# Will this change to a Trainium2 kernel pass its check?

The kernel runs 3 model parts in a row (internlm, longf, tinymoe) on the 8 cores of one Trainium2 chip. It is written with Tile and Bass and kept as a source tree under src/, which a build step joins into one file. The check builds it, runs it in the instruction-level simulator with the race detector on, and compares the outputs with a reference. The source before the change passes.

## The change

~~~diff
--- a/src/common/memory.py
+++ b/src/common/memory.py
@@ -4,7 +4,8 @@
 X_OWN = WEIGHTS2 + 23_040
 Y_ALL = X_OWN + 2560
 PARTS = Y_ALL + 8192
-BIASES = PARTS + 6144 + 1024
+FIRST = PARTS + 6144
+BIASES = FIRST + 4096
 WORK = BIASES + 1792
 WORK_END = END
 EARLY = C
--- a/src/internlm/attention.py
+++ b/src/internlm/attention.py
@@ -4,6 +4,7 @@
 from src.common.types import BF16, F32, P
 from src.internlm.config import HEAD, QUERIES, SCALE, TILES
 BANK_TILES = 4
+LATER = (0, TILES - 1)
 def score(k, plan, i, g):
     ring = k.pairs if i < BANK_TILES else k.wide
     out = ring.take("score", [P, i + 1, P], F32)
@@ -13,28 +14,29 @@
         k.nc.tensor.matmul(out[:, first:last, :], lhsT=query, rhs=keys[:, first:last, :], start=True, stop=last <= i)
     chain(k.nc, out[:, i, :], [(k.consts.ident[:], k.consts.upto[:])], start=False)
     return out
+def score_heads(k, plan, i):
+    plan.scores[i] = [score(k, plan, i, g)[:].rearrange("t j r -> t (j r)") for g in range(QUERIES)]
 def begin_weights(k, plan, i):
-    scores = [score(k, plan, i, g)[:].rearrange("t j r -> t (j r)") for g in range(QUERIES)]
     tiles = plan.weighted[i] = [plan.weights.take() for _ in range(QUERIES)]
     flat = [t[:].rearrange("t j r -> t (j r)")[:, : (i + 1) * P] for t in tiles]
     plan.scored[i] = flat, plan.small.take()[:]
-    exponents(k.nc, flat, scores, SCALE, plan.scored[i][1])
+    exponents(k.nc, flat, plan.scores[i], SCALE, plan.scored[i][1])
 def end_weights(k, plan, i):
     normalize(k.nc, *plan.scored[i])
 def weigh(k, plan, i):
+    score_heads(k, plan, i)
     begin_weights(k, plan, i)
     end_weights(k, plan, i)
-def flip_weights(k, plan, i):
+def flip_weights(k, plan, i, engines=("dve", "act")):
     count = i + 1
     turned = plan.weightsT.take()
-    turns = k.pairs if count == TILES else k.turns
-    for g, engine in enumerate(("dve", "act")):
-        bank = turns.take("turn", [P, count, P], BF16)
+    for g, engine in enumerate(engines):
+        bank = (k.flips if i in LATER else k.turns).take("turn", [P, count, P], BF16)
         flip(k.nc, bank, [plan.weighted[i][g][:, j, :] for j in range(count)], k.consts.ident)
         copy(k.nc, engine, turned[:, :count, g, :], bank[:])
     plan.weighted[i] = turned
 def mix_values(k, link, plan, i):
-    out = (k.sums if i == TILES - 1 else k.mixes).take("mix", [HEAD, QUERIES, P], F32)
+    out = (k.sums if i in LATER else k.mixes).take("mix", [HEAD, QUERIES, P], F32)
     chain(k.nc, out[:], [(plan.v[:, j, :], plan.weighted[i][:, j]) for j in range(i + 1)])
     mix = plan.mix.take()
     copy(k.nc, "act", mix[:], out[:])
--- a/src/internlm/loads.py
+++ b/src/internlm/loads.py
@@ -2,10 +2,10 @@
 from src.common.types import P
 from src.internlm.config import ANGLE_PARTS, CHUNKS, QUERIES, STEPS, TILES, WEIGHTS
 from src.internlm.tokens import far_columns, near_columns
-def projection_loads(k, plan, c):
+def projection_loads(k, plan, c, weights):
     size = STEPS // CHUNKS
-    for (name, _), tile in zip(WEIGHTS, plan.w[c]):
-        src = k.ins[f"internlm_{name}"][:, :].rearrange("(p s) n -> p s n", s=STEPS)
+    for w in weights:
+        tile, src = plan.w[c][w], k.ins[f"internlm_{WEIGHTS[w][0]}"][:, :].rearrange("(p s) n -> p s n", s=STEPS)
         yield Load(tile, tile[:], src[:, c * size : (c + 1) * size, :])
 def angle_loads(k, plan, part):
     rows = slice(ANGLE_PARTS[part][0] * P, (ANGLE_PARTS[part][-1] + 1) * P)
@@ -15,11 +15,13 @@
     x = [Load(plan.x[i], plan.x[i][:], k.ins["internlm_x"][i * P : (i + 1) * P, :]) for i in range(TILES)]
     yield Load(plan.gain_row, plan.gain_row[:], k.ins["internlm_g_a"][:].unsqueeze(0), "scalar")
     yield x[0]
-    yield from projection_loads(k, plan, 0)
+    yield from projection_loads(k, plan, 0, (1, 2))
     yield x[1]
+    yield from projection_loads(k, plan, 1, (1, 2))
     yield from angle_loads(k, plan, 0)
-    yield from projection_loads(k, plan, 1)
     yield x[2]
+    yield from projection_loads(k, plan, 0, (0,))
+    yield from projection_loads(k, plan, 1, (0,))
     yield from angle_loads(k, plan, 1)
     yield from x[3:]
 def output_loads(k, plan, core):
--- a/src/internlm/plan.py
+++ b/src/internlm/plan.py
@@ -1,5 +1,5 @@
 from src.common.arena import A, B, C, D, Ring
-from src.common.memory import GATHERED, WORK, WORK_END, X_OWN, Y_ALL
+from src.common.memory import FIRST, GATHERED, WORK, WORK_END, X_OWN, Y_ALL
 from src.common.types import BF16, CORES, F32, P
 from src.internlm.config import ANGLE_PARTS, CHUNKS, FAR_COLUMNS, HEAD, NEAR_COLUMNS, PACK, QUERIES, STEPS, TILES, TURNED, WEIGHTS, WIDTH
 class Plan:
@@ -7,13 +7,13 @@
         a = k.arena
         tiles = range(TILES)
         self.x = [a.sbuf("x", [P, WIDTH], BF16, C + 4096 * i, "load-attn1") for i in tiles]
-        size, at, self.w = STEPS // CHUNKS, C + 20_480, []
-        for c in range(CHUNKS):
-            self.w.append([])
-            for name, width in WEIGHTS:
-                self.w[c].append(a.sbuf(name, [P, size, width], BF16, at, "load-attn1"))
-                at += size * width * 2
+        s, self.w = k.area(C + 20_480, C + 36_864), [[None] * len(WEIGHTS) for _ in range(CHUNKS)]
+        for w in (1, 2, 0):
+            for c in range(CHUNKS):
+                name, width = WEIGHTS[w]
+                self.w[c][w] = s.take(name, [P, STEPS // CHUNKS, width], BF16, "load-attn1" if w else "load-attn2")
         self.xT = Ring(a, "xT", [P, STEPS, P], BF16, D, 2, "attn1")
+        self.first_xT = a.sbuf("first_xT", [P, STEPS, P], BF16, FIRST, "attn1-attn2")
         self.mix_all = [a.sbuf("mix_all", [P, CORES, QUERIES, P], BF16, GATHERED + 4096 * i, "load-proj1") for i in tiles]
         s = k.area(D + 28_672, D + 36_864)
         self.w_near = s.take("w_near", [P, CORES, QUERIES, NEAR_COLUMNS], BF16, "load-proj1")
@@ -37,6 +37,7 @@
         ]
         self.root = s.take("root", [P, TILES], F32, "load-attn1")
         self.mean_square = s.take("mean_square", [P, TILES], F32, "load-attn1")
+        self.squares = s.take("squares", [P, 2], F32, "load-attn1")
         self.raw = s.ring("raw", [P, TURNED, HEAD], BF16, 1, "attn1")
         self.qk = s.ring("qk", [P, TURNED, HEAD], BF16, 1, "attn1")
         self.part = s.ring("part", [P, 2, TURNED, HEAD], BF16, 1, "attn1")
@@ -46,7 +47,8 @@
         self.weightsT = s.ring("weightsT", [P, TILES, QUERIES, P], BF16, 1, "attn1")
         self.small = s.ring("small", [P, 4, QUERIES], F32, 4, "attn1")
         self.mix = s.ring("mix", [P, QUERIES, P], BF16, 3, "attn1")
-        self.scaled, self.flipped, self.projected, self.heads, self.scored, self.weighted = {}, {}, {}, {}, {}, {}
+        self.scaled, self.flipped, self.projected, self.raws, self.heads = {}, {}, {}, {}, {}
+        self.scores, self.scored, self.weighted = {}, {}, {}
     def angles_of(self, i):
         part = next(n for n, tiles in enumerate(ANGLE_PARTS) if i in tiles)
         return [t[:, i - ANGLE_PARTS[part][0], :] for t in self.angles[part]]
--- a/src/internlm/qkv.py
+++ b/src/internlm/qkv.py
@@ -1,37 +1,45 @@
 from src.common.evac import copy, scaled
 from src.common.pe import flip
 from src.common.types import ALU, BF16, F32, P
-from src.internlm.config import CHUNKS, HEAD, QKV, STEPS, TURNED
-def project(k, plan, i, steps):
-    if steps[0] == 0:
-        plan.projected[i] = k.heads.take("qkv", [P, QKV], F32)
-    out, xT, size = plan.projected[i], plan.flipped[i], STEPS // CHUNKS
-    for s in steps:
-        at = 0
-        for tile in plan.w[s // size]:
-            width = tile.shape[-1]
-            start, stop = (s, at) == (0, 0), s == STEPS - 1 and at + width == QKV
-            rhs = tile[:, s % size, :]
-            k.nc.tensor.matmul(out[:, at : at + width], lhsT=xT[:, s, :], rhs=rhs, start=start, stop=stop, skip_group_check=True)
-            at += width
-def turn_heads(k, plan, i):
-    nc = k.nc
-    root, qkv = plan.root[:, i : i + 1], plan.projected[i]
-    raw, part, qk = plan.raw.take(), plan.part.take(), plan.qk.take()
-    scaled(nc, "act", raw[:].rearrange("t h e -> t (h e)"), qkv[:, 0 : TURNED * HEAD], root)
-    scaled(nc, "act", plan.v[:, i, :], qkv[:, TURNED * HEAD :], root)
-    pairs, straight, crossed, out = (t.rearrange("t h (two e) -> t h two e", two=2) for t in (raw[:], part[:, 0], part[:, 1], qk[:]))
+from src.internlm.config import CHUNKS, HEAD, QKV, QUERIES, STEPS, TURNED, WEIGHTS
+QUERY, KEY = range(QUERIES), range(QUERIES, TURNED)
+SIZE = STEPS // CHUNKS
+def spot(weight):
+    at = sum(width for _, width in WEIGHTS[:weight])
+    return slice(at, at + WEIGHTS[weight][1])
+def open_bank(k, plan, i):
+    plan.projected[i] = k.heads.take("qkv", [P, QKV], F32)
+def project(k, plan, i, chunk, weights, start, stop):
+    out, xT = plan.projected[i], plan.flipped[i]
+    for n in range(SIZE):
+        for w in weights:
+            first, last = (n, w) == (0, weights[0]), (n, w) == (SIZE - 1, weights[-1])
+            rhs = plan.w[chunk][w][:, n, :]
+            lhsT = xT[:, chunk * SIZE + n, :]
+            k.nc.tensor.matmul(out[:, spot(w)], lhsT=lhsT, rhs=rhs, start=start and first, stop=stop and last, skip_group_check=True)
+def scale_heads(k, plan, i, heads=range(TURNED)):
+    some, root, qkv = slice(heads[0], heads[-1] + 1), plan.root[:, i : i + 1], plan.projected[i]
+    raw = plan.raws[i] = plan.raw.take()
+    wide = qkv[:, heads[0] * HEAD : (heads[-1] + 1) * HEAD]
+    scaled(k.nc, "act", raw[:, some].rearrange("t h e -> t (h e)"), wide, root)
+    if heads[-1] == KEY[0]:
+        scaled(k.nc, "act", plan.v[:, i, :], qkv[:, TURNED * HEAD :], root)
+def turn_heads(k, plan, i, heads=range(TURNED)):
+    nc, count, some = k.nc, len(heads), slice(heads[0], heads[-1] + 1)
+    raw, part, qk = plan.raws[i], plan.part.take(), plan.qk.take()
+    views = (raw[:, some], part[:, 0, some], part[:, 1, some], qk[:, some])
+    pairs, straight, crossed, out = (t.rearrange("t h (two e) -> t h two e", two=2) for t in views)
     cos, sin = plan.angles_of(i)
-    cos = cos.unsqueeze(1).unsqueeze(1).to_broadcast([P, TURNED, 2, HEAD // 2])
-    sin = sin.unsqueeze(1).to_broadcast([P, TURNED, HEAD // 2])
+    cos = cos.unsqueeze(1).unsqueeze(1).to_broadcast([P, count, 2, HEAD // 2])
+    sin = sin.unsqueeze(1).to_broadcast([P, count, HEAD // 2])
     nc.vector.tensor_tensor(straight, pairs, cos, ALU.mult)
     for half in range(2):
         nc.vector.tensor_tensor(crossed[:, :, half, :], pairs[:, :, 1 - half, :], sin, ALU.mult)
     for half, op in enumerate((ALU.subtract, ALU.add)):
         nc.vector.tensor_tensor(out[:, :, half, :], straight[:, :, half, :], crossed[:, :, half, :], op)
     plan.heads[i] = qk
-def flip_heads(k, plan, i):
-    bank = k.flips.take("flip", [P, TURNED, P], BF16)
-    flip(k.nc, bank, [plan.heads[i][:, h, :] for h in range(TURNED)], k.consts.ident)
-    copy(k.nc, "dve", plan.qkT[:, i], bank[:])
+def flip_heads(k, plan, i, heads=range(TURNED)):
+    bank = k.flips.take("flip", [P, len(heads), P], BF16)
+    flip(k.nc, bank, [plan.heads[i][:, h, :] for h in heads], k.consts.ident)
+    copy(k.nc, "dve", plan.qkT[:, i, heads[0] : heads[-1] + 1], bank[:])
 
--- a/src/internlm/tokens.py
+++ b/src/internlm/tokens.py
@@ -18,14 +18,21 @@
 def scale_tokens(k, plan, i):
     plan.scaled[i] = plan.xg.take()
     k.nc.vector.tensor_tensor(plan.scaled[i][:], plan.x[i][:], plan.gain[:], ALU.mult)
+def square_half(k, plan, i, half):
+    columns = slice(half * WIDTH // 2, (half + 1) * WIDTH // 2)
+    mean_square(k.nc, plan.squares[:, half : half + 1], plan.x[i][:, columns], WIDTH, plan.junk.take()[:, columns])
+def add_squares(k, plan, i, core):
+    k.nc.gpsimd.tensor_tensor(plan.mean_square[:, i : i + 1], plan.squares[:, 0:1], plan.squares[:, 1:2], ALU.add)
+    roots(k, plan, i, core)
 def statistics(k, plan, i, core):
-    one = slice(i, i + 1)
-    mean_square(k.nc, plan.mean_square[:, one], plan.x[i][:], WIDTH, plan.junk.take()[:])
-    inverse_root(k.nc, plan.root[:, one], plan.mean_square[:, one], EPS, k.consts.half[:])
+    mean_square(k.nc, plan.mean_square[:, i : i + 1], plan.x[i][:], WIDTH, plan.junk.take()[:])
+    roots(k, plan, i, core)
+def roots(k, plan, i, core):
+    inverse_root(k.nc, plan.root[:, i : i + 1], plan.mean_square[:, i : i + 1], EPS, k.consts.half[:])
     k.nc.gpsimd.tensor_copy(plan.x_near[:, i, :], plan.x[i][:, near_columns(core)])
     k.nc.gpsimd.tensor_copy(plan.x_far[:, i, :], plan.x[i][:, far_columns(core)])
 def flip_tokens(k, plan, i):
-    xT = plan.flipped[i] = plan.xT.take()
+    xT = plan.flipped[i] = plan.xT.take() if i else plan.first_xT
     blocks = plan.scaled[i][:].rearrange("t (p s) -> t s p", s=STEPS)
     for half, engine in enumerate(("dve", "act")):
         bank = k.flips.take("flip", [P, HALF, P], BF16)
--- a/src/longf/plan.py
+++ b/src/longf/plan.py
@@ -26,11 +26,11 @@
         s = k.area(WORK, WORK_END - 1760)
         self.mix = s.take("mix2", [P, TOKENS], BF16, "attn2-ffn2")
         self.mix_all = s.take("mix2_all", [P, CORES, OWN], BF16, "attn2-ffn2")
-        self.near_wide = s.ring("near_wide", [NEAR, WIDTH], BF16, 1, "crit2")
         self.scored, self.weighted, self.flipped = {}, {}, {}
     def _near(self, k):
         s = k.area(LATE, LATE + 24_576)
         self.xT = s.ring("x2T", [P, STEPS, P], BF16, 2, "attn2-crit2")
+        self.near_wide = s.ring("near_wide", [NEAR, WIDTH], BF16, 1, "crit2")
         self.near_mix = s.take("near_mix", [P, NEAR], BF16, "attn2-crit2")
         self.near_mix_all = s.take("near_mix_all", [P, CORES, NEAR], BF16, "attn2-crit2")
         self.near_mask = s.take("near_mask", [NEAR, NEAR_TILES * P], BF16, "attn2-crit2")
--- a/src/schedule.py
+++ b/src/schedule.py
@@ -9,7 +9,6 @@
 from src.internlm import output as output1
 from src.internlm import qkv as qkv1
 from src.internlm import tokens as tokens1
-from src.internlm.config import STEPS as STEPS1
 from src.internlm.config import TILES as TILES1
 from src.internlm.plan import Plan as Plan1
 from src.longf import attention as attention2
@@ -25,8 +24,7 @@
 from src.tinymoe import tokens as tokens3
 from src.tinymoe.pipeline import Pipeline
 from src.tinymoe.plan import Plan as Plan3
-QUARTER = STEPS1 // 4
-LATER_SENDS = 13
+LATER_SENDS = 14
 class Schedule:
     def __init__(self, k):
         self.k = k
@@ -46,22 +44,41 @@
     def begin(self):
         self.load(loads1.first_loads(self.k, self.one))
         self.core, self.pool_core = self.k.nc.sync.partition_id(), self.k.nc.gpsimd.partition_id()
-        self.connect([t[:] for t in self.one.mix_all[:-1] + [self.one.y_near[i] for i in (1, 2, 3)]], 2 * TILES1 - 3, spare=LATER_SENDS)
+        self.connect([t[:] for t in self.one.mix_all[1:-1] + [self.one.y_near[i] for i in (1, 2, 3)]], 2 * TILES1 - 4, spare=LATER_SENDS)
     def internlm(self):
         k, p = self.k, self.one
+        def kv(i, c):
+            if c == 0:
+                qkv1.open_bank(k, p, i)
+            qkv1.project(k, p, i, c, (1, 2), c == 0, (i, c) == (0, 1))
+        def q(i, c):
+            if (i, c) == (0, 0):
+                qkv1.open_bank(k, p, i)
+            qkv1.project(k, p, i, c, (0,), (i, c) == (0, 0), c == 1)
         return {
             "load_w_o": lambda: self.load(loads1.output_loads(k, p, self.pool_core)),
             "stats": lambda i: tokens1.statistics(k, p, i, self.pool_core),
+            "square": lambda i, half: tokens1.square_half(k, p, i, half),
+            "add_squares": lambda i: tokens1.add_squares(k, p, i, self.pool_core),
             "flip": lambda i: tokens1.flip_tokens(k, p, i),
             "spread_gain": lambda: tokens1.spread_gain(k, p),
             "scale": lambda i: tokens1.scale_tokens(k, p, i),
-            "project": lambda i, q: qkv1.project(k, p, i, range(q * QUARTER, (q + 1) * QUARTER)),
+            "kv": kv,
+            "q": q,
+            "raise_heads": lambda i: qkv1.scale_heads(k, p, i),
+            "raise_key": lambda: qkv1.scale_heads(k, p, 0, qkv1.KEY),
+            "raise_query": lambda: qkv1.scale_heads(k, p, 0, qkv1.QUERY),
             "turn": lambda i: qkv1.turn_heads(k, p, i),
+            "turn_key": lambda: qkv1.turn_heads(k, p, 0, qkv1.KEY),
+            "turn_query": lambda: qkv1.turn_heads(k, p, 0, qkv1.QUERY),
+            "flip_key": lambda: qkv1.flip_heads(k, p, 0, qkv1.KEY),
+            "flip_query": lambda: qkv1.flip_heads(k, p, 0, qkv1.QUERY),
             "flip_heads": lambda i: qkv1.flip_heads(k, p, i),
             "weigh": lambda i: attention1.weigh(k, p, i),
             "begin_weights": lambda i: attention1.begin_weights(k, p, i),
             "end_weights": lambda i: attention1.end_weights(k, p, i),
-            "flip_weights": lambda i: attention1.flip_weights(k, p, i),
+            "flip_weights": lambda i, *engines: attention1.flip_weights(k, p, i, engines or ("dve", "act")),
+            "score": lambda i: attention1.score_heads(k, p, i),
             "mix": lambda i: attention1.mix_values(k, self.link, p, i),
             "near_out": lambda i: output1.project_near(k, self.link, p, i),
             "far_out": lambda i: output1.project_far(k, p, i),
@@ -75,8 +92,8 @@
             arrivals = (p.near_mix_all, p.near_parts, p.near_out_rows, self.one.mix_all[-1], self.one.y_near[4])
             self.connect([t[:] for t in arrivals], 5, "near")
         def last_links():
-            arrivals = (p.mix_all, p.midT_all, *p.parts, self.three.parts, self.three.y_all)
-            self.connect([*(t[:] for t in arrivals), self.one.far[:, :, :]], 8, "last")
+            arrivals = (p.mix_all, p.midT_all, *p.parts, self.three.parts, self.three.y_all, self.one.mix_all[0])
+            self.connect([*(t[:] for t in arrivals), self.one.far[:, :, :]], 9, "last")
         group = attention2.near_group()
         tile = attention2.tile_group
         near_steps = (
--- a/src/score.py
+++ b/src/score.py
@@ -10,8 +10,19 @@
 spread_gain = step("spread_gain")
 scale = step("scale")
 load_w_o = step("load_w_o")
-project = step("project")
+kv = step("kv")
+q = step("q")
+raise_heads = step("raise_heads")
+raise_key = step("raise_key")
+raise_query = step("raise_query")
 turn = step("turn")
+turn_key = step("turn_key")
+turn_query = step("turn_query")
+flip_key = step("flip_key")
+flip_query = step("flip_query")
+score = step("score")
+square = step("square")
+add_squares = step("add_squares")
 flip_heads = step("flip_heads")
 weigh = step("weigh")
 flip_weights = step("flip_weights")
@@ -63,14 +74,13 @@
 load_lower = step("load_lower")
 INTERNLM = (
     spread_gain(), wake(20), scale(0), flip(0), stats(0), load_biases(), load_rows(),
-    project(0, 0), project(0, 1), scale(1), flip(1), stats(1), scale(2), project(0, 2), project(0, 3), turn(0), load_w_o(), stats(2),
-    load_heads(), project(1, 0), project(1, 1), flip(2), project(1, 2), scale(3), flip_heads(0), weigh(0), project(1, 3),
-    turn(1), stats(3),
-    project(2, 0), project(2, 1), flip_heads(1), flip_weights(0), flip(3), weigh(1), mix(0), project(2, 2), scale(4),
-    project(2, 3), turn(2), stats(4), late_consts(),
-    project(3, 0), flip_heads(2), flip_weights(1), project(3, 1), mix(1), weigh(2), flip(4), project(3, 2), project(3, 3),
-    turn(3), flip_weights(2), project(4, 0), flip_heads(3), mix(2), weigh(3), project(4, 1), project(4, 2), project(4, 3),
-    flip_weights(3), turn(4), mix(3), near_out(1), flip_heads(4), begin_weights(4), near_out(2), end_weights(4), near_out(3),
+    kv(0, 0), scale(1), flip(1), stats(1), kv(0, 1), raise_key(), turn_key(), scale(2), load_w_o(), load_heads(),
+    kv(1, 0), kv(1, 1), flip_key(), flip(2), stats(2), q(1, 0), q(1, 1), scale(3), raise_heads(1), turn(1), kv(2, 0),
+    flip(3), stats(3), kv(2, 1), flip_heads(1), q(2, 0), score(1), begin_weights(1), q(2, 1), raise_heads(2), end_weights(1), turn(2),
+    kv(3, 0), late_consts(), kv(3, 1), flip_weights(1), scale(4), q(3, 0), flip_heads(2), mix(1), q(3, 1), raise_heads(3),
+    score(2), begin_weights(2), turn(3), square(4, 0), flip(4), flip_heads(3), end_weights(2), score(3), flip_weights(2, "act", "act"),
+    begin_weights(3), kv(4, 0), mix(2), kv(4, 1), end_weights(3), flip_weights(3), square(4, 1), add_squares(4), q(4, 0), mix(3), q(4, 1),
+    raise_heads(4), turn(4), near_out(1), flip_heads(4), score(4), begin_weights(4), near_out(2), end_weights(4), near_out(3),
 )
 CROSSING = (
     links(0), near_consts(), flip2(0), project2(0), flip2(1), flip_heads2(0), project2(1), flip2(2), mark(1),
@@ -78,20 +88,20 @@
 )
 LONGF = (
     near_attend(0), mix(4), near_attend(1), near(0), warm(2), near_attend(2), near_attend(3),
-    flip_rows(), weigh2(0), mark(2), load_small(), load_lift(0, 1, after=2), load_lift(1, after=2), near_out(4),
+    flip_rows(), weigh2(0), mark(2), load_small(), load_lift(0, 1, after=2), load_lift(1, after=2), q(0, 0), q(0, 1), raise_query(), near_out(4),
     near(1), far_out(3), near(2), far_out(2), near(3), near(4), near(5), near(6),
-    weigh2(1), flip2(3), project2(3),
-    merge_gains(), near(7), near(8), mark_sent(3), load_lower(0, after=3), load_lift(2), flip_heads2(3), far_out(4), far_out(0), near_out(0),
-    load_own(),
+    turn_query(), weigh2(1), flip2(3), project2(3),
+    merge_gains(), near(7), near(8), mark_sent(3), load_lower(0, after=3), load_lift(2), flip_heads2(3), far_out(4), flip_query(), load_own(),
+    score(0), begin_weights(0),
 )
 TINYMOE = (
-    flip3(), keep3(), far_out(1), links(1), flip_weights2(0), mix2(0), weigh2(2), flip_weights2(1), lift(0, 0), mix2(1), lift(0, 1),
-    flip_weights2(2),
-    weigh2(3), mix2(2), lift(0, 2), lift(0, 3), flip_weights2(3), mix2(3), own(0), load_lower(1), load_lift(3),
-    load_lower(2), lift(1, 0), scales(), send_far(), lift(1, 1), lift(1, 2), factors(), gate(0), lift(1, 3), gate(1),
-    spread_norm(0), spread_norm(1), lower(0), lift(2, 0), lift(2, 1), own(1), lift(2, 2), lift(2, 3), own(2), mark_sent(6),
-    load_lift(4, after=6), load_lower(3), load_lower(4), gate(2), lower(1), expert(3), own_lift(0), own_lift(1), own_lift(2),
+    flip3(), keep3(), far_out(1), end_weights(0), links(1), flip_weights2(0), mix2(0), weigh2(2), flip_weights2(1), lift(0, 0), mix2(1),
+    lift(0, 1), flip_weights2(2), weigh2(3), mix2(2), flip_weights(0), lift(0, 2), lift(0, 3), flip_weights2(3), mix2(3), own(0), mix(0),
+    load_lower(1), load_lift(3),
+    load_lower(2), lift(1, 0), scales(), lift(1, 1), lift(1, 2), factors(), gate(0), lift(1, 3), gate(1),
+    spread_norm(0), spread_norm(1), far_out(0), near_out(0), send_far(), lower(0), lift(2, 0), lift(2, 1), own(1), lift(2, 2), lift(2, 3), own(2),
+    mark_sent(6), load_lift(4, after=6), load_lower(3), load_lower(4), gate(2), lower(1), expert(3), own_lift(0), own_lift(1), own_lift(2),
     own_lower(0), own_lower(1), own(3), own_lower(2), own_lower(3), own(4),
-    store_near(1, 2, 3, 4), store_far(), expert(4), own(5), lower(4), finish(0), own(6), finish(1), finish(2),
+    store_near(1, 2, 3, 4), store_far(), expert(4), lower(4), finish(0), own(5), own(6), finish(1), finish(2),
 )
 
--- a/src/tinymoe/plan.py
+++ b/src/tinymoe/plan.py
@@ -19,9 +19,9 @@
             self.up.append(a.sbuf("up", [P, STEPS, HIDDEN], BF16, lift + MATRIX, lift_life))
             self.down.append(a.sbuf("down", [P, HIDDEN_STEPS, WIDTH], BF16, lower, lower_life))
         s = k.area(WORK + 2048, WORK_END - 1760)
+        self.hT = s.take("hT", [P, STEPS, TOKENS], BF16, "moe-moe2")
         self.gated = s.ring("gated", [P, HIDDEN_STEPS, TOKENS], F32, 2, "moe-moe2")
         self.lifted = s.ring("lifted", [P, HIDDEN_STEPS, TOKENS], F32, 2, "moe-moe2")
-        self.hT = s.take("hT", [P, STEPS, TOKENS], BF16, "moe-moe2")
         self.root = s.take("root3", [P, TOKENS], F32, "moe-moe2")
         self.factor = s.take("factor", [P, EXPERTS, TOKENS], F32, "moe-moe2")
         source = SOURCE_WIDTH // P
@@ -36,7 +36,7 @@
         self.gain_raw = s.take("gain3", [P, STEPS // 2, 2], BF16, "attn2-moe2")
         self.merged = s.take("merged", [P, 2, STEPS], F32, "attn2-moe2")
         self.gates = s.take("gates", [TOKENS, EXPERTS], BF16, "attn2-moe2")
-        s = k.area(GATHERED, GATHERED + 10_240)
+        s = k.area(GATHERED + 4096, GATHERED + 12_288)
         self.parts = s.take("parts3", [TOKENS, WIDTH], BF16, "ffn2-out")
         self.y_all = s.take("y3_all", [TOKENS, WIDTH], BF16, "ffn2-out")
         self.part = a.sbuf("part3", [TOKENS, WIDTH], BF16, C, "moe2-out")
~~~

## Review

This listing asks which files exist in src, so that the memory map, the arena and the schedule touched by the change can be located.

~~~text
$ wc -l src/*
    1 src/NAME
  206 src/build.py
   64 src/common/arena.py
   41 src/common/consts.py
   11 src/common/evac.py
   25 src/common/exchange.py
   30 src/common/first.py
   12 src/common/memory.py
   41 src/common/norms.py
   11 src/common/order.py
   15 src/common/pe.py
   29 src/common/program.py
    7 src/common/rows.py
   15 src/common/softmax.py
   23 src/common/stream.py
   11 src/common/types.py
   41 src/internlm/attention.py
   17 src/internlm/config.py
   28 src/internlm/loads.py
   46 src/internlm/output.py
   52 src/internlm/plan.py
   36 src/internlm/qkv.py
   33 src/internlm/tokens.py
   63 src/longf/attention.py
   23 src/longf/config.py
   34 src/longf/loads.py
   73 src/longf/near.py
   85 src/longf/own.py
   19 src/longf/params.py
   62 src/longf/plan.py
   14 src/longf/qkv.py
   11 src/longf/tokens.py
   11 src/main.py
  181 src/schedule.py
   96 src/score.py
   10 src/tinymoe/config.py
   42 src/tinymoe/experts.py
   18 src/tinymoe/loads.py
   18 src/tinymoe/output.py
   37 src/tinymoe/pipeline.py
   42 src/tinymoe/plan.py
   49 src/tinymoe/tokens.py
 1683 total
~~~

The listing answered the question: src holds common/arena.py and common/memory.py for placement and schedule.py and score.py for order. This read asks how the arena places a tile, what a life string such as load-attn1 means and how rings and pools share bytes or banks.

~~~text
$ cat -n src/common/arena.py | sed -n '1,64p'
1	from math import prod
2	from src.common.types import BYTES
3	SLOT = 36_864
4	A, B, C, D = (n * SLOT for n in range(4))
5	SMALL = 4 * SLOT
6	END = 212_800
7	BANK = 2048
8	PHASES = ("load", "attn1", "proj1", "attn2", "crit2", "ffn2", "moe", "moe2", "out")
9	def size_of(shape, dtype):
10	    return -(-prod(shape[1:]) * BYTES[dtype] // 32) * 32
11	class Arena:
12	    def __init__(self, tc, stack):
13	        self.pool = stack.enter_context(tc.sbuf_pool(name="arena", bufs=1))
14	        self.banks = stack.enter_context(tc.psum_pool(name="banks", bufs=1))
15	        self.spots = []
16	        self.count = 0
17	    def fresh(self, name):
18	        self.count += 1
19	        return f"{name}_{self.count}"
20	    def claim(self, name, at, size, life):
21	        first, last = (PHASES.index(x) for x in (life.split("-") * 2)[:2])
22	        assert at % 32 == 0 and at + size <= END, (name, at, size)
23	        for other, lo, hi, since, until in self.spots:
24	            clash = at < hi and lo < at + size and first <= until and since <= last
25	            assert not clash, f"{name} and {other} share bytes"
26	        self.spots.append((name, at, at + size, first, last))
27	    def put(self, name, shape, dtype, at):
28	        label = self.fresh(name)
29	        return self.pool.tile(list(shape), dtype, name=label, tag=label, offset=at)
30	    def sbuf(self, name, shape, dtype, at, life):
31	        self.claim(name, at, size_of(shape, dtype), life)
32	        return self.put(name, shape, dtype, at)
33	    def psum(self, name, shape, dtype, bank):
34	        assert bank + -(-prod(shape[1:]) * BYTES[dtype] // BANK) <= 8, name
35	        label = self.fresh(name)
36	        return self.banks.tile(list(shape), dtype, name=label, tag=label, offset=bank * BANK)
37	class Area:
38	    def __init__(self, arena, start, end):
39	        self.arena, self.at, self.end = arena, start, end
40	    def _room(self, name, shape, dtype, count=1):
41	        at = self.at
42	        self.at += size_of(shape, dtype) * count
43	        assert self.at <= self.end, f"{name} ends at {self.at}, past {self.end}"
44	        return at
45	    def take(self, name, shape, dtype, life):
46	        return self.arena.sbuf(name, shape, dtype, self._room(name, shape, dtype), life)
47	    def ring(self, name, shape, dtype, count, life):
48	        return Ring(self.arena, name, shape, dtype, self._room(name, shape, dtype, count), count, life)
49	class Banks:
50	    def __init__(self, arena, banks, width=1):
51	        self.arena, self.places, self.turn = arena, banks[::width], 0
52	    def take(self, name, shape, dtype):
53	        bank = self.places[self.turn % len(self.places)]
54	        self.turn += 1
55	        return self.arena.psum(name, shape, dtype, bank)
56	class Ring:
57	    def __init__(self, arena, name, shape, dtype, at, count, life):
58	        self.arena, self.name, self.shape, self.dtype, self.at, self.count, self.turn = arena, name, list(shape), dtype, at, count, 0
59	        self.size = size_of(shape, dtype)
60	        arena.claim(name, at, self.size * count, life)
61	    def take(self):
62	        at = self.at + self.size * (self.turn % self.count)
63	        self.turn += 1
64	        return self.arena.put(self.name, self.shape, self.dtype, at)
~~~

This read asks how Plan1 lays out its tiles before the change, which lives they carry and in which regions the gathered, near and work tiles of InternLM lie.

~~~text
$ cat -n src/internlm/plan.py | sed -n '1,52p'
1	from src.common.arena import A, B, C, D, Ring
2	from src.common.memory import GATHERED, WORK, WORK_END, X_OWN, Y_ALL
3	from src.common.types import BF16, CORES, F32, P
4	from src.internlm.config import ANGLE_PARTS, CHUNKS, FAR_COLUMNS, HEAD, NEAR_COLUMNS, PACK, QUERIES, STEPS, TILES, TURNED, WEIGHTS, WIDTH
5	class Plan:
6	    def __init__(self, k):
7	        a = k.arena
8	        tiles = range(TILES)
9	        self.x = [a.sbuf("x", [P, WIDTH], BF16, C + 4096 * i, "load-attn1") for i in tiles]
10	        size, at, self.w = STEPS // CHUNKS, C + 20_480, []
11	        for c in range(CHUNKS):
12	            self.w.append([])
13	            for name, width in WEIGHTS:
14	                self.w[c].append(a.sbuf(name, [P, size, width], BF16, at, "load-attn1"))
15	                at += size * width * 2
16	        self.xT = Ring(a, "xT", [P, STEPS, P], BF16, D, 2, "attn1")
17	        self.mix_all = [a.sbuf("mix_all", [P, CORES, QUERIES, P], BF16, GATHERED + 4096 * i, "load-proj1") for i in tiles]
18	        s = k.area(D + 28_672, D + 36_864)
19	        self.w_near = s.take("w_near", [P, CORES, QUERIES, NEAR_COLUMNS], BF16, "load-proj1")
20	        self.w_far = s.take("w_far", [P, CORES, QUERIES, FAR_COLUMNS], BF16, "load-proj1")
21	        self.y = Ring(a, "y", [P, NEAR_COLUMNS], BF16, B + 24_576, 3, "proj1-attn2")
22	        s = k.area(X_OWN, Y_ALL)
23	        self.x_near = s.take("x_near", [P, TILES, NEAR_COLUMNS], BF16, "load-proj1")
24	        self.x_far = s.take("x_far", [P, TILES, FAR_COLUMNS], BF16, "load-proj1")
25	        self.y_near = {
26	            i: a.sbuf("y_near", [P, CORES, NEAR_COLUMNS], BF16, Y_ALL + 1536 * (i - 1), "load-attn2") for i in tiles if i
27	        }
28	        self.y_far = a.sbuf("y_far", [P, PACK], BF16, Y_ALL + 6144, "load-attn2")
29	        self.far = k.nc.dram_tensor("far", [CORES, P, PACK], BF16)
30	        self.junk = Ring(a, "junk", [P, WIDTH], BF16, A + 24_576, 1, "load-attn1")
31	        self.xg = Ring(a, "xg", [P, WIDTH], BF16, A + 28_672, 2, "load-attn1")
32	        self.gain = a.sbuf("gain", [P, WIDTH], BF16, B + 25_600, "load-attn1")
33	        self.gain_row = a.sbuf("gain_row", [1, WIDTH], BF16, B + 29_696, "load")
34	        s = k.area(WORK, WORK_END)
35	        self.angles = [
36	            [s.take(name, [P, len(part), HEAD // 2], BF16, "load-attn1") for name in ("cos", "sin")] for part in ANGLE_PARTS
37	        ]
38	        self.root = s.take("root", [P, TILES], F32, "load-attn1")
39	        self.mean_square = s.take("mean_square", [P, TILES], F32, "load-attn1")
40	        self.raw = s.ring("raw", [P, TURNED, HEAD], BF16, 1, "attn1")
41	        self.qk = s.ring("qk", [P, TURNED, HEAD], BF16, 1, "attn1")
42	        self.part = s.ring("part", [P, 2, TURNED, HEAD], BF16, 1, "attn1")
43	        self.qkT = s.take("qkT", [P, TILES, TURNED, P], BF16, "attn1")
44	        self.v = s.take("v", [P, TILES, HEAD], BF16, "attn1")
45	        self.weights = s.ring("weights", [P, TILES, P], BF16, 2, "attn1")
46	        self.weightsT = s.ring("weightsT", [P, TILES, QUERIES, P], BF16, 1, "attn1")
47	        self.small = s.ring("small", [P, 4, QUERIES], F32, 4, "attn1")
48	        self.mix = s.ring("mix", [P, QUERIES, P], BF16, 3, "attn1")
49	        self.scaled, self.flipped, self.projected, self.heads, self.scored, self.weighted = {}, {}, {}, {}, {}, {}
50	    def angles_of(self, i):
51	        part = next(n for n, tiles in enumerate(ANGLE_PARTS) if i in tiles)
52	        return [t[:, i - ANGLE_PARTS[part][0], :] for t in self.angles[part]]
~~~

This read asks which tiles TinyMoE places in WORK, GATHERED and C and which lives they carry, since hT and parts3 move there.

~~~text
$ cat -n src/tinymoe/plan.py | sed -n '1,42p'
1	from src.common.arena import A, B, C, D
2	from src.common.memory import GATHERED, WORK, WORK_END
3	from src.common.types import BF16, F32, P
4	from src.tinymoe.config import EXPERTS, HIDDEN, HIDDEN_STEPS, SOURCE_WIDTH, STEPS, TOKENS, WIDTH
5	MATRIX = 12_288
6	PLACES = (
7	    (A, "attn1-moe", A + 2 * MATRIX, "attn2-moe"),
8	    (B, "load-moe", B + 2 * MATRIX, "crit2-moe"),
9	    (C + MATRIX, "ffn2-moe", C, "moe"),
10	    (A, "moe2", A + 2 * MATRIX, "moe2"),
11	    (B, "moe2", B + 2 * MATRIX, "moe2"),
12	)
13	class Plan:
14	    def __init__(self, k):
15	        a = k.arena
16	        self.gate, self.up, self.down = [], [], []
17	        for lift, lift_life, lower, lower_life in PLACES:
18	            self.gate.append(a.sbuf("gate", [P, STEPS, HIDDEN], BF16, lift, lift_life))
19	            self.up.append(a.sbuf("up", [P, STEPS, HIDDEN], BF16, lift + MATRIX, lift_life))
20	            self.down.append(a.sbuf("down", [P, HIDDEN_STEPS, WIDTH], BF16, lower, lower_life))
21	        s = k.area(WORK + 2048, WORK_END - 1760)
22	        self.gated = s.ring("gated", [P, HIDDEN_STEPS, TOKENS], F32, 2, "moe-moe2")
23	        self.lifted = s.ring("lifted", [P, HIDDEN_STEPS, TOKENS], F32, 2, "moe-moe2")
24	        self.hT = s.take("hT", [P, STEPS, TOKENS], BF16, "moe-moe2")
25	        self.root = s.take("root3", [P, TOKENS], F32, "moe-moe2")
26	        self.factor = s.take("factor", [P, EXPERTS, TOKENS], F32, "moe-moe2")
27	        source = SOURCE_WIDTH // P
28	        d = k.area(D + 3520, GATHERED)
29	        self.scale = d.take("scale3", [TOKENS, 1], F32, "moe")
30	        self.high = d.take("high", [TOKENS, 1], BF16, "moe")
31	        self.low = d.take("low", [TOKENS, 1], F32, "moe")
32	        self.scales = d.take("scales", [TOKENS, 2, TOKENS], BF16, "moe")
33	        self.yT = d.take("yT", [P, source, TOKENS], BF16, "moe-moe2")
34	        self.squares = d.take("squares", [P, source, TOKENS], BF16, "moe")
35	        self.hidden = k.area(D, D + 1536).ring("hidden3", [P, HIDDEN_STEPS, TOKENS], BF16, 2, "moe-moe2")
36	        self.gain_raw = s.take("gain3", [P, STEPS // 2, 2], BF16, "attn2-moe2")
37	        self.merged = s.take("merged", [P, 2, STEPS], F32, "attn2-moe2")
38	        self.gates = s.take("gates", [TOKENS, EXPERTS], BF16, "attn2-moe2")
39	        s = k.area(GATHERED, GATHERED + 10_240)
40	        self.parts = s.take("parts3", [TOKENS, WIDTH], BF16, "ffn2-out")
41	        self.y_all = s.take("y3_all", [TOKENS, WIDTH], BF16, "ffn2-out")
42	        self.part = a.sbuf("part3", [TOKENS, WIDTH], BF16, C, "moe2-out")
~~~

Hazard named: tile 0 of InternLM now works inside LONGF while gain3, merged and gates may share WORK bytes. This read asks in which order the steps of INTERNLM, CROSSING, LONGF and TINYMOE stand before the change, and which lines the change leaves in place between its hunks.

~~~text
$ cat -n src/score.py | sed -n '60,96p'
60	expert = step("expert")
61	finish = step("finish")
62	load_lift = step("load_lift")
63	load_lower = step("load_lower")
64	INTERNLM = (
65	    spread_gain(), wake(20), scale(0), flip(0), stats(0), load_biases(), load_rows(),
66	    project(0, 0), project(0, 1), scale(1), flip(1), stats(1), scale(2), project(0, 2), project(0, 3), turn(0), load_w_o(), stats(2),
67	    load_heads(), project(1, 0), project(1, 1), flip(2), project(1, 2), scale(3), flip_heads(0), weigh(0), project(1, 3),
68	    turn(1), stats(3),
69	    project(2, 0), project(2, 1), flip_heads(1), flip_weights(0), flip(3), weigh(1), mix(0), project(2, 2), scale(4),
70	    project(2, 3), turn(2), stats(4), late_consts(),
71	    project(3, 0), flip_heads(2), flip_weights(1), project(3, 1), mix(1), weigh(2), flip(4), project(3, 2), project(3, 3),
72	    turn(3), flip_weights(2), project(4, 0), flip_heads(3), mix(2), weigh(3), project(4, 1), project(4, 2), project(4, 3),
73	    flip_weights(3), turn(4), mix(3), near_out(1), flip_heads(4), begin_weights(4), near_out(2), end_weights(4), near_out(3),
74	)
75	CROSSING = (
76	    links(0), near_consts(), flip2(0), project2(0), flip2(1), flip_heads2(0), project2(1), flip2(2), mark(1),
77	    load_lift(0, 0, after=1), flip_heads2(1), project2(2), flip_weights(4), flip_heads2(2),
78	)
79	LONGF = (
80	    near_attend(0), mix(4), near_attend(1), near(0), warm(2), near_attend(2), near_attend(3),
81	    flip_rows(), weigh2(0), mark(2), load_small(), load_lift(0, 1, after=2), load_lift(1, after=2), near_out(4),
82	    near(1), far_out(3), near(2), far_out(2), near(3), near(4), near(5), near(6),
83	    weigh2(1), flip2(3), project2(3),
84	    merge_gains(), near(7), near(8), mark_sent(3), load_lower(0, after=3), load_lift(2), flip_heads2(3), far_out(4), far_out(0), near_out(0),
85	    load_own(),
86	)
87	TINYMOE = (
88	    flip3(), keep3(), far_out(1), links(1), flip_weights2(0), mix2(0), weigh2(2), flip_weights2(1), lift(0, 0), mix2(1), lift(0, 1),
89	    flip_weights2(2),
90	    weigh2(3), mix2(2), lift(0, 2), lift(0, 3), flip_weights2(3), mix2(3), own(0), load_lower(1), load_lift(3),
91	    load_lower(2), lift(1, 0), scales(), send_far(), lift(1, 1), lift(1, 2), factors(), gate(0), lift(1, 3), gate(1),
92	    spread_norm(0), spread_norm(1), lower(0), lift(2, 0), lift(2, 1), own(1), lift(2, 2), lift(2, 3), own(2), mark_sent(6),
93	    load_lift(4, after=6), load_lower(3), load_lower(4), gate(2), lower(1), expert(3), own_lift(0), own_lift(1), own_lift(2),
94	    own_lower(0), own_lower(1), own(3), own_lower(2), own_lower(3), own(4),
95	    store_near(1, 2, 3, 4), store_far(), expert(4), own(5), lower(4), finish(0), own(6), finish(1), finish(2),
96	)
~~~

What do the docs say about a tile placed at a given offset over older tiles?

~~~text
$ grep -rnE 'offset=|overlap|same bytes|released?\b' docs
(library or docs, not printed)
~~~

The grep pointed to docs/trainium-docs/programming-models/02-tile.md lines 36 to 62: tiles placed with offset= may overlap, a first write waits for the last use of tiles written earlier there, and one instruction whose source tile and target tile are different tiles on shared bytes is refused as a deadlock. What happens to an older tile used after a newer one was written?

~~~text
$ cat -n docs/trainium-docs/programming-models/02-tile.md | sed -n '20,98p'
(library or docs, not printed)
~~~

This grep asks which numeric sizes config.py files give for InternLM and TinyMoE, so that the offsets of the tiles in WORK can be summed for both models.

~~~text
$ grep -rnE '^(TILES|WIDTH|STEPS|CHUNKS|HEAD|QUERIES|QKV|TURNED|WEIGHTS|ANGLE_PARTS|NEAR|NEAR_OWN|NEAR_TILES|OWN|TOKENS|HIDDEN|HIDDEN_STEPS|ROWS|HALF|HEADS|EXPERTS|SOURCE_WIDTH|CORES|P|NEAR_COLUMNS|FAR_COLUMNS|PACK|READ|BYTES|CORES, P|P, CORES)\b.*=|^[A-Z_, 0-9]+ = ' src
src/tinymoe/tokens.py:7:SOURCE_STEPS = SOURCE_WIDTH // P
src/tinymoe/tokens.py:8:ORDER = [n + at for n in range(SOURCE_STEPS) for at in range(0, STEPS, SOURCE_STEPS)]
src/tinymoe/config.py:1:TOKENS = 96
src/tinymoe/config.py:2:WIDTH = 1536
src/tinymoe/config.py:3:SOURCE_WIDTH = 768
src/tinymoe/config.py:4:EXPERTS = 5
src/tinymoe/config.py:5:HIDDEN = 512
src/tinymoe/config.py:6:STEPS = WIDTH // 128
src/tinymoe/config.py:7:HIDDEN_STEPS = HIDDEN // 128
src/tinymoe/config.py:8:OWN = TOKENS // 8
src/tinymoe/config.py:9:BANK_COLUMNS = 512
src/tinymoe/config.py:10:EPS = 1e-6
src/tinymoe/plan.py:5:MATRIX = 12_288
src/tinymoe/plan.py:6:PLACES = (
src/tinymoe/loads.py:3:PIECES = 2
src/tinymoe/pipeline.py:4:WIDE = [P, HIDDEN_STEPS, TOKENS]
src/main.py:3:EIGHT = ("core_a", "core_b", "hbm")
src/score.py:64:INTERNLM = (
src/score.py:75:CROSSING = (
src/score.py:79:LONGF = (
src/score.py:87:TINYMOE = (
src/schedule.py:28:QUARTER = STEPS1 // 4
src/schedule.py:29:LATER_SENDS = 13
src/internlm/tokens.py:7:HALF = STEPS // 2
src/internlm/config.py:1:TOKENS = 640
src/internlm/config.py:2:WIDTH = 2048
src/internlm/config.py:3:TILES = TOKENS // 128
src/internlm/config.py:4:EPS = 1e-6
src/internlm/config.py:5:SCALE = 0.088388348
src/internlm/config.py:6:HEAD = 128
src/internlm/config.py:7:QUERIES = 2
src/internlm/config.py:8:STEPS = WIDTH // 128
src/internlm/config.py:9:TURNED = QUERIES + 1
src/internlm/config.py:10:QKV = (QUERIES + 2) * HEAD
src/internlm/config.py:11:WEIGHTS = (("w_q", QUERIES * HEAD), ("w_k", HEAD), ("w_v", HEAD))
src/internlm/config.py:12:CHUNKS = 2
src/internlm/config.py:13:ANGLE_PARTS = (range(1), range(1, TILES))
src/internlm/config.py:14:READ = 768
src/internlm/config.py:15:NEAR_COLUMNS = READ // 8
src/internlm/config.py:16:FAR_COLUMNS = (WIDTH - READ) // 8
(108 lines in all)
~~~

Tile page line 48 answered it: a tile's first write waits for the last use of tiles written earlier on its bytes. The grep gave InternLM and TinyMoE sizes. From WORK, weightsT spans 12128 to 14688 and gain3, merged, gates span 12800 to 12960, while flip_weights(0) now follows load_small. Which steps read merged and gates?

~~~text
$ cat -n src/tinymoe/tokens.py | sed -n '1,49p'
1	from src.common.norms import scale_and_shift
2	from src.common.pe import chain, flip
3	from src.common.types import ALU, BF16, F32, FN, P
4	from src.longf.config import NORMS, ROW_NORMS
5	from src.longf.params import norm_of, pair_columns
6	from src.tinymoe.config import EPS, EXPERTS, SOURCE_WIDTH, STEPS, TOKENS
7	SOURCE_STEPS = SOURCE_WIDTH // P
8	ORDER = [n + at for n in range(SOURCE_STEPS) for at in range(0, STEPS, SOURCE_STEPS)]
9	def merge_gains(k, plan, before):
10	    for which in range(2):
11	        row = ROW_NORMS + NORMS.index(("g_m", "b_m")[which])
12	        source = before.params[:, SOURCE_STEPS : 2 * SOURCE_STEPS, row]
13	        for at in range(0, STEPS, SOURCE_STEPS):
14	            gain = plan.gain_raw[:].rearrange("p s b -> p (s b)")[:, at : at + SOURCE_STEPS]
15	            k.nc.vector.tensor_tensor(plan.merged[:, which, at : at + SOURCE_STEPS], source, gain, ALU.mult)
16	def flip_tokens(k, plan, before):
17	    plan.banks = []
18	    for b in range(2):
19	        bank = k.flips.take("flip", [P, SOURCE_STEPS // 2, TOKENS], BF16)
20	        flip(k.nc, bank, [before.near_out_rows[:, pair_columns(n)] for n in range(b, SOURCE_STEPS, 2)], k.consts.ident)
21	        plan.banks.append(bank)
22	    for n in ORDER:
23	        gain, bias = (plan.merged[:, which, n : n + 1] for which in range(2))
24	        scale_and_shift(k.nc, ("dve", "act")[n % 2], plan.hT[:, n, :], plan.banks[n % 2][:, n % SOURCE_STEPS // 2, :], gain, bias)
25	def keep_tokens(k, plan, before):
26	    for n in range(SOURCE_STEPS):
27	        gain, bias = norm_of(before, "m", n, pairs=True)
28	        scale_and_shift(k.nc, ("dve", "act")[n % 2], plan.yT[:, n, :], plan.banks[n % 2][:, n // 2, :], gain, bias)
29	def scales(k, plan):
30	    nc = k.nc
31	    nc.scalar.activation(plan.squares[:], plan.yT[:], FN.Square)
32	    total = k.sums.take("squares", [TOKENS, 1], F32)
33	    chain(nc, total[:], [(plan.squares[:, n, :], k.consts.one[:]) for n in range(SOURCE_STEPS)])
34	    nc.vector.tensor_scalar(plan.scale[:], total[:], scalar1=1.0 / SOURCE_WIDTH, scalar2=EPS, op0=ALU.mult, op1=ALU.add)
35	    nc.gpsimd.tensor_tensor(plan.scale[:], plan.scale[:], k.consts.half[:TOKENS, :], ALU.pow)
36	    nc.vector.tensor_copy(plan.high[:], plan.scale[:])
37	    nc.vector.tensor_tensor(plan.low[:], plan.scale[:], plan.high[:], ALU.subtract)
38	    for n, part in enumerate((plan.high, plan.low)):
39	        nc.vector.tensor_scalar_mul(plan.scales[:, n, :], k.consts.ident[:TOKENS, :TOKENS], part[:])
40	def factors(k, plan):
41	    nc = k.nc
42	    both = [plan.scales[:, n, :] for n in range(2)]
43	    root = k.sums.take("root", [P, TOKENS], F32)
44	    chain(nc, root[:], [(k.consts.one[:TOKENS, :].to_broadcast([TOKENS, P]), scale) for scale in both])
45	    nc.vector.tensor_copy(plan.root[:], root[:])
46	    factor = k.sums.take("factor", [P, EXPERTS, TOKENS], F32)
47	    for x in range(EXPERTS):
48	        chain(nc, factor[:, x, :], [(plan.gates[:, x : x + 1].to_broadcast([TOKENS, P]), scale) for scale in both])
49	    nc.vector.tensor_copy(plan.factor[:], factor[:])
~~~

Tokens lines 9 to 49 answered it: factors reads gates on the tensor engine; merge_gains and flip_tokens use merged. This grep asks which other lines of src read or write gain_raw, merged and gates.

~~~text
$ grep -rnE 'gain_raw|\.merged|\.gates|\.factor\b|\.lifted|\.gated|three\.root|plan\.root|mix_all|plan\.mix\b|near_wide|\.hT\b|small_loads|y3_all|\.y_all|\.x_near|\.x_far' src
src/tinymoe/tokens.py:14:            gain = plan.gain_raw[:].rearrange("p s b -> p (s b)")[:, at : at + SOURCE_STEPS]
src/tinymoe/tokens.py:15:            k.nc.vector.tensor_tensor(plan.merged[:, which, at : at + SOURCE_STEPS], source, gain, ALU.mult)
src/tinymoe/tokens.py:23:        gain, bias = (plan.merged[:, which, n : n + 1] for which in range(2))
src/tinymoe/tokens.py:24:        scale_and_shift(k.nc, ("dve", "act")[n % 2], plan.hT[:, n, :], plan.banks[n % 2][:, n % SOURCE_STEPS // 2, :], gain, bias)
src/tinymoe/tokens.py:45:    nc.vector.tensor_copy(plan.root[:], root[:])
src/tinymoe/tokens.py:48:        chain(nc, factor[:, x, :], [(plan.gates[:, x : x + 1].to_broadcast([TOKENS, P]), scale) for scale in both])
src/tinymoe/tokens.py:49:    nc.vector.tensor_copy(plan.factor[:], factor[:])
src/tinymoe/experts.py:9:        last = chain(k.nc, bank[:, f, :], [(w[:, s, f * P : (f + 1) * P], plan.hT[:, s, :]) for s in ORDER])
src/tinymoe/experts.py:18:    gated, lifted, hidden = plan.gated.take(), plan.lifted.take(), plan.hidden.take()
src/tinymoe/experts.py:20:    nc.vector.tensor_tensor(gated[:], sums[0][:], plan.root[:].unsqueeze(1).to_broadcast(wide), ALU.mult)
src/tinymoe/experts.py:22:    nc.vector.tensor_tensor(lifted[:], sums[1][:], plan.factor[:, x, :].unsqueeze(1).to_broadcast(wide), ALU.mult)
src/tinymoe/output.py:11:    mine = plan.y_all[0:OWN, :]
src/tinymoe/output.py:16:    plan.landed = link.to_first([plan.y_all[:]], [(lambda rank: plan.y_all[rank * OWN : (rank + 1) * OWN, :], mine)])
src/tinymoe/output.py:18:    k.nc.sync.dma_start(out=k.outs[2][:, :], in_=plan.y_all[:])
src/tinymoe/plan.py:22:        self.gated = s.ring("gated", [P, HIDDEN_STEPS, TOKENS], F32, 2, "moe-moe2")
src/tinymoe/plan.py:23:        self.lifted = s.ring("lifted", [P, HIDDEN_STEPS, TOKENS], F32, 2, "moe-moe2")
src/tinymoe/plan.py:24:        self.hT = s.take("hT", [P, STEPS, TOKENS], BF16, "moe-moe2")
src/tinymoe/plan.py:26:        self.factor = s.take("factor", [P, EXPERTS, TOKENS], F32, "moe-moe2")
src/tinymoe/plan.py:36:        self.gain_raw = s.take("gain3", [P, STEPS // 2, 2], BF16, "attn2-moe2")
src/tinymoe/plan.py:37:        self.merged = s.take("merged", [P, 2, STEPS], F32, "attn2-moe2")
src/tinymoe/plan.py:38:        self.gates = s.take("gates", [TOKENS, EXPERTS], BF16, "attn2-moe2")
src/tinymoe/plan.py:41:        self.y_all = s.take("y3_all", [TOKENS, WIDTH], BF16, "ffn2-out")
src/tinymoe/loads.py:4:def small_loads(k, plan):
src/tinymoe/loads.py:5:    yield Load(plan.gates, plan.gates[:], k.ins["tinymoe_gates"][:, :])
src/tinymoe/loads.py:6:    yield Load(plan.gain_raw, plan.gain_raw[:], k.ins["tinymoe_g_m"][:].rearrange("(s p b) -> p s b", p=P, b=2), "gpsimd")
src/tinymoe/pipeline.py:7:        self.lifted, self.scaled, self.opened, self.closed, self.lowered = (
src/tinymoe/pipeline.py:12:        banks, gated, lifted, hidden = lift_banks(k), plan.gated.take(), plan.lifted.take(), plan.hidden.take()
src/tinymoe/pipeline.py:15:            (self.lifted, 2): list(matrices),
src/tinymoe/pipeline.py:16:            (self.scaled, 2): [*banks, plan.root, plan.factor],
src/tinymoe/pipeline.py:19:            (self.lowered, 1): [plan.down[x - 1], before, *sums, plan.hT],
src/tinymoe/pipeline.py:23:                lift_matrix(k, plan, w, bank, range(HIDDEN_STEPS)).then_inc(self.lifted, 1)
src/tinymoe/pipeline.py:28:        root, factor = (t.unsqueeze(1).to_broadcast(WIDE) for t in (plan.root[:], plan.factor[:, x, :]))
src/tinymoe/pipeline.py:29:        nc.vector.wait_ge(self.lifted, 1)
src/tinymoe/pipeline.py:33:        nc.vector.wait_ge(self.lifted, 2)
src/schedule.py:49:        self.connect([t[:] for t in self.one.mix_all[:-1] + [self.one.y_near[i] for i in (1, 2, 3)]], 2 * TILES1 - 3, spare=LATER_SENDS)
src/schedule.py:75:            arrivals = (p.near_mix_all, p.near_parts, p.near_out_rows, self.one.mix_all[-1], self.one.y_near[4])
src/schedule.py:78:            arrivals = (p.mix_all, p.midT_all, *p.parts, self.three.parts, self.three.y_all)
src/schedule.py:161:            "load_small": lambda: self.load(loads3.small_loads(k, p)),
src/internlm/tokens.py:24:    inverse_root(k.nc, plan.root[:, one], plan.mean_square[:, one], EPS, k.consts.half[:])
src/internlm/tokens.py:25:    k.nc.gpsimd.tensor_copy(plan.x_near[:, i, :], plan.x[i][:, near_columns(core)])
(60 lines in all)
~~~

loads.py line 5 fills gates in load_small. This read asks whether Stream.load emits the DMA of gates and gain3 at once in program order or postpones it, which decides if load_small writes gates before flip_weights(0).

~~~text
$ cat -n src/common/stream.py | sed -n '1,23p'
1	from dataclasses import dataclass
2	from itertools import cycle, groupby
3	from typing import Any
4	@dataclass(frozen=True)
5	class Load:
6	    tile: Any
7	    out: Any
8	    src: Any
9	    queue: str = "sync"
10	class Stream:
11	    def __init__(self, tc, marks, ring=12, soft=3):
12	        self.tc, self.nc, self.marks, self.count = tc, tc.nc, marks, 0
13	        self.hard = cycle([tc.alloc_semaphore(f"stream_{n}") for n in range(ring)])
14	        self.soft = cycle([tc.alloc_semaphore(f"soft_{n}") for n in range(soft)])
15	    def load(self, loads, mark=None):
16	        for _, group in groupby(loads, key=lambda load: id(load.tile)):
17	            group = [(next(self.soft if load.queue == "gpsimd" else self.hard), load) for load in group]
18	            self.count += 1
19	            with self.tc.tile_critical(name=f"load_{self.count}", done={(sem, 16): [load.tile] for sem, load in group}):
20	                if mark is not None:
21	                    self.marks.hold(getattr(self.nc, group[0][1].queue), mark)
22	                for sem, load in group:
23	                    getattr(self.nc, load.queue).dma_start(out=load.out, in_=load.src).then_inc(sem, 16)
~~~

Stream line 23 answered it: a load emits its DMA where the step stands, so gates are written in LONGF before flip_weights(0). This grep asks whether the documentation describes when a tile is allocated and released, as a whole slot or by regions, and what the scheduler reports as a slot wait.

~~~text
$ grep -rnE '[Ss]lot.*(wait|releas|free)|(wait|releas|free).*slot|whole tile|sub-?region|byte range' docs/trainium-docs/programming-models/02-tile.md
(library or docs, not printed)
~~~

The Tile page grep showed line 48, on first writes, and line 206, on the written order inside a manual_schedule region: the build is refused as a deadlock if an instruction lacks a pool slot that nothing but an instruction written behind it on its own engine would free. Does the check stop on that cycle?

## Verdict

1. The change moves the query half of tile 0 into LONGF, and flip_weights(0) and mix(0) into TINYMOE, ahead of factors().
2. WORK offsets: angles 1280, root, mean_square and squares 96, raw, qk and part 3072, qkT 3840, v 1280, weights 2560 sum to 12128; weightsT spans 12128 to 14688. From 2048, hT 2304, gated 3072, lifted 3072, root3 384, factor 1920 reach 12800; gain3, merged, gates fill 12800 to 12960. Lives in arena.claim (attn1 against attn2-moe2) miss this.
3. Before, flip_weights(4) in CROSSING and mix(4) in LONGF, the last listed users of weightsT, preceded load_small.
4. Now load_small writes gates (loads.py 5, stream.py 23) before flip_weights(0). By Tile page line 48, the first write of the new weightsT waits for the last use of gates, the tensor-engine chain in factors (tokens.py 48). That chain stands behind mix(0) on the tensor engine, and mix(0) reads weightsT: a cycle, so a written order that cannot run. Line 206 names the refusal for a slot freed on the same engine; here the copies are on the vector and scalar engines and the chain is on the tensor engine.
5. Closed: v and weights end before gate(0) and factors().
6. Open: the copies touch 12128 to 12640; if Tile compares accessed bytes, no cycle arises. Whole-tile slots are likely. Mark counts were not read.

Forecast: deadlock.

## The check

~~~text
tile_stack_internlm_longf_tinymoe.py: 40 modules, 1567 lines
E   concourse.bass_interp.DeadlockException: Deadlock detected!
E   Tile weightsT_303_2770 (needed by I-2776, InstTensorCopy from src/common/evac.py:4) is waiting for a slot of tag 'weightsT_303' (without tag= or offset=, a tile's tag is its name) of pool 'arena' (bufs=1); live tiles on the bytes of that tag's free slots: gates_103_215.
E   Tile flip_307_2826 (needed by I-2827, InstMatmult from src/common/pe.py:10) is waiting for a slot of tag 'flip_307' (without tag= or offset=, a tile's tag is its name) of pool 'banks' (bufs=1); live tiles on the bytes of that tag's free slots: turn_304_2771.
E   If tiles on the same bytes must be live at the same time, give one of them other bytes, for example with offset= or a larger ring window.
Core 0 deadlocked waiting for tile slot weightsT_303_2770 (space=SB, bytes=327680, tag=Some("weightsT_303_arena_97")) in I-2776
Core 0 deadlocked waiting for tile slot weightsT_303_2770 (space=SB, bytes=327680, tag=Some("weightsT_303_arena_97")) in I-2773
Core 0 deadlocked waiting for tile slot flip_307_2826 (space=PSUM, bytes=262144, tag=Some("flip_307_banks_100")) in I-2827
(cores stuck: [0]; every core's waits and its program are in check.log)
1 failed
~~~

## Finding the cause

The check stopped on the cycle: weightsT waits for a slot whose bytes gates still holds. Plan lines 28 to 34 of tinymoe fill D+3520 plus 32, 32, 32, 384, 1152 and 1152, so D+6304 to GATHERED looks free. Which other lines place tiles from D or GATHERED?

~~~text
$ grep -rnE '\bD\b( \+|,)|GATHERED|gain_raw|three\.(gates|merged)' src
src/tinymoe/tokens.py:14:            gain = plan.gain_raw[:].rearrange("p s b -> p (s b)")[:, at : at + SOURCE_STEPS]
src/tinymoe/plan.py:2:from src.common.memory import GATHERED, WORK, WORK_END
src/tinymoe/plan.py:28:        d = k.area(D + 3520, GATHERED)
src/tinymoe/plan.py:35:        self.hidden = k.area(D, D + 1536).ring("hidden3", [P, HIDDEN_STEPS, TOKENS], BF16, 2, "moe-moe2")
src/tinymoe/plan.py:36:        self.gain_raw = s.take("gain3", [P, STEPS // 2, 2], BF16, "attn2-moe2")
src/tinymoe/plan.py:39:        s = k.area(GATHERED + 4096, GATHERED + 12_288)
src/tinymoe/loads.py:6:    yield Load(plan.gain_raw, plan.gain_raw[:], k.ins["tinymoe_g_m"][:].rearrange("(s p b) -> p s b", p=P, b=2), "gpsimd")
src/internlm/plan.py:1:from src.common.arena import A, B, C, D, Ring
src/internlm/plan.py:2:from src.common.memory import FIRST, GATHERED, WORK, WORK_END, X_OWN, Y_ALL
src/internlm/plan.py:15:        self.xT = Ring(a, "xT", [P, STEPS, P], BF16, D, 2, "attn1")
src/internlm/plan.py:17:        self.mix_all = [a.sbuf("mix_all", [P, CORES, QUERIES, P], BF16, GATHERED + 4096 * i, "load-proj1") for i in tiles]
src/internlm/plan.py:18:        s = k.area(D + 28_672, D + 36_864)
src/common/memory.py:1:from src.common.arena import C, D, END
src/common/memory.py:13:GATHERED = D + 8192
src/longf/plan.py:2:from src.common.memory import BIASES, EARLY, GATHERED, LATE, PARTS, WEIGHTS2, WORK, WORK_END, X_OWN, Y_ALL
src/longf/plan.py:43:        s = k.area(D + 1536, D + 3520)
src/longf/plan.py:58:        s = k.area(GATHERED + 12_288, GATHERED + 20_480)
~~~

This grep asks whether check.log names further tiles or engines that wait on slots besides weightsT_303 and flip_307, which would point to a second cause.

~~~text
$ grep -rnE 'waiting for|live tiles|Deadlock' check.log
2:Core 0, ins I-2828, InstMatmult from src/common/pe.py:10 deadlocked waiting for instruction I-2827, InstMatmult from src/common/pe.py:10 to start in instruction I-2828
3:Core 0, ins I-2830, InstTensorCopy from src/common/evac.py:6 deadlocked waiting for instruction I-2827, InstMatmult from src/common/pe.py:10 to complete in instruction I-2830
4:Core 0, ins I-2830, InstTensorCopy from src/common/evac.py:6 deadlocked waiting for instruction I-2828, InstMatmult from src/common/pe.py:10 to complete in instruction I-2830
5:Core 0, ins I-2830, InstTensorCopy from src/common/evac.py:6 deadlocked waiting for instruction I-2773, InstTensorCopy from src/common/evac.py:6 to start in instruction I-2830
6:Core 0, ins I-2832, InstMatmult from src/common/pe.py:10 deadlocked waiting for instruction I-2828, InstMatmult from src/common/pe.py:10 to start in instruction I-2832
7:Core 0, ins I-2833, InstMatmult from src/common/pe.py:10 deadlocked waiting for instruction I-2832, InstMatmult from src/common/pe.py:10 to start in instruction I-2833
8:Core 0, ins I-2835, InstTensorCopy from src/common/evac.py:4 deadlocked waiting for instruction I-2832, InstMatmult from src/common/pe.py:10 to complete in instruction I-2835
9:Core 0, ins I-2835, InstTensorCopy from src/common/evac.py:4 deadlocked waiting for instruction I-2833, InstMatmult from src/common/pe.py:10 to complete in instruction I-2835
10:Core 0, ins I-2835, InstTensorCopy from src/common/evac.py:4 deadlocked waiting for instruction I-2776, InstTensorCopy from src/common/evac.py:4 to start in instruction I-2835
11:Core 0, ins I-2837, InstMatmult from src/common/pe.py:6 deadlocked waiting for instruction I-2830, InstTensorCopy from src/common/evac.py:6 to complete in instruction I-2837
12:Core 0, ins I-2837, InstMatmult from src/common/pe.py:6 deadlocked waiting for instruction I-2833, InstMatmult from src/common/pe.py:10 to start in instruction I-2837
13:Core 0, ins I-2838, InstMatmult from src/common/pe.py:6 deadlocked waiting for instruction I-2830, InstTensorCopy from src/common/evac.py:6 to complete in instruction I-2838
14:Core 0, ins I-2838, InstMatmult from src/common/pe.py:6 deadlocked waiting for instruction I-2837, InstMatmult from src/common/pe.py:6 to start in instruction I-2838
15:Core 0, ins I-2839, InstMatmult from src/common/pe.py:6 deadlocked waiting for instruction I-2835, InstTensorCopy from src/common/evac.py:4 to complete in instruction I-2839
16:Core 0, ins I-2839, InstMatmult from src/common/pe.py:6 deadlocked waiting for instruction I-2838, InstMatmult from src/common/pe.py:6 to start in instruction I-2839
17:Core 0, ins I-2840, InstMatmult from src/common/pe.py:6 deadlocked waiting for instruction I-2835, InstTensorCopy from src/common/evac.py:4 to complete in instruction I-2840
18:Core 0, ins I-2840, InstMatmult from src/common/pe.py:6 deadlocked waiting for instruction I-2838, InstMatmult from src/common/pe.py:6 to start in instruction I-2840
[cut]
~~~

The grep answered it: in D+3520 to GATHERED src places the d area of tinymoe plan.py line 28 and, earlier, the xT ring of life attn1. The log lines show one chain, behind weightsT. Does the kernel pass with gain3, merged and gates in that d area?

The message names weightsT_303, needed by the second copy of flip_weights(0) (I-2776; the first, I-2773, is listed as waiting for it too), waiting for bytes that gates_103 holds. From WORK, weightsT spans 12128 to 14688 in src/internlm/plan.py, while gain3, merged and gates span 12800 to 12960 in src/tinymoe/plan.py lines 36 to 38. load_small writes gates in LONGF, and factors (src/tinymoe/tokens.py line 48) reads them on the tensor engine. The change to TINYMOE in src/score.py puts flip_weights(0) and mix(0) between the two. The copies wait for the end of gates, later flips and mix(0) on the tensor engine wait for the copies, and factors stands behind them there: the written order cannot run. The flip_307 wait on turn_304 follows from the first copy.

~~~diff
--- a/src/tinymoe/plan.py
+++ b/src/tinymoe/plan.py
@@ -33,9 +33,9 @@
         self.yT = d.take("yT", [P, source, TOKENS], BF16, "moe-moe2")
         self.squares = d.take("squares", [P, source, TOKENS], BF16, "moe")
         self.hidden = k.area(D, D + 1536).ring("hidden3", [P, HIDDEN_STEPS, TOKENS], BF16, 2, "moe-moe2")
-        self.gain_raw = s.take("gain3", [P, STEPS // 2, 2], BF16, "attn2-moe2")
-        self.merged = s.take("merged", [P, 2, STEPS], F32, "attn2-moe2")
-        self.gates = s.take("gates", [TOKENS, EXPERTS], BF16, "attn2-moe2")
+        self.gain_raw = d.take("gain3", [P, STEPS // 2, 2], BF16, "attn2-moe2")
+        self.merged = d.take("merged", [P, 2, STEPS], F32, "attn2-moe2")
+        self.gates = d.take("gates", [TOKENS, EXPERTS], BF16, "attn2-moe2")
         s = k.area(GATHERED + 4096, GATHERED + 12_288)
         self.parts = s.take("parts3", [TOKENS, WIDTH], BF16, "ffn2-out")
         self.y_all = s.take("y3_all", [TOKENS, WIDTH], BF16, "ffn2-out")
~~~

The three tiles then lie from D+6304 to D+6464, bytes that xT left in INTERNLM, so weightsT gets its slot at once and the build likely completes. The run likely passes with matching outputs; a further hazard in the unread mark counts is the remaining doubt.

~~~text
tile_stack_internlm_longf_tinymoe.py: 40 modules, 1567 lines
Relative error of output 0 in the simulator: 3.709e-03
Relative error of output 1 in the simulator: 6.801e-03
Relative error of output 2 in the simulator: 7.680e-03
1 passed
~~~

## Why

Tile's scheduler stopped the changed build with a deadlock over tile slots. Counted from WORK, weightsT (src/internlm/plan.py) spans 12128 to 14688 and gates (src/tinymoe/plan.py) 12928 to 12960. load_small writes gates in LONGF and factors reads it on the tensor engine; the changed src/score.py puts flip_weights(0) and mix(0) between them. The copies into weightsT wait for gates, mix(0) needs the copies, and factors follows mix(0) on the tensor engine: a cycle. The message names gates; the check passed once gain3, merged and gates moved to the D area, a run that does not isolate gates. In these versions, writing a new weightsT while gates on its bytes awaited a read listed behind mix(0) failed; ending weightsT use before load_small, or separate bytes, held.

Read before the verdict: src/common/arena.py:1-64, src/internlm/plan.py:1-52, src/tinymoe/plan.py:1-42, src/score.py:60-96, docs/trainium-docs/programming-models/02-tile.md:20-98, src/tinymoe/tokens.py:1-49, src/common/stream.py:1-23.
